# Will this change to a Trainium2 kernel pass its check?

The kernel runs 3 model parts in a row (bertl, mixerl, mpt1b) on the 8 cores of one Trainium2 chip. It is written with Tile and Bass and kept as a source tree under src/, which a build step joins into one file. The check builds it, runs it in the instruction-level simulator with the race detector on, and compares the outputs with a reference. The source before the change passes.

## The change

~~~diff
--- a/src/bertl/attention.py
+++ b/src/bertl/attention.py
@@ -89,29 +89,28 @@
     yield softmax.divide(k, sums[1], mix[:, :, 1, :], 6)
     softmax.send(k, 0)
     yield Done("mix0_sent")
-    yield Done("mix0", 3.5, 1.8)
+    yield Done("mix0", 2.0, 1.2)
 def owners(k):
     r = oproj.Rows(k, 0)
     yield qkv.augment(k, "q", 1, 128, 640)
-    for t in (1, 2, 3):
-        yield scores.one_tile(k, 1, scores.negated(k, 2), t)
-        if t == 1:
-            k.stream.catch_up(18, k.last_max, k.stream.EARLY)
-        yield k.warmer.step(3)
-        if t < 3:
-            yield k["rows"].spread(t - 1)
+    yield scores.one_tile(k, 1, scores.negated(k, 2), 1)
+    k.stream.catch_up(14, k.last_max, k.stream.EARLY)
+    yield k.warmer.step(3)
+    yield scores.one_tile(k, 1, scores.negated(k, 2), 2)
+    yield k["rows"].spread(0)
+    yield Need("mix0")
+    yield r.turn()
+    yield Idle("v")
+    for h in range(2):
+        yield scores.one_tile(k, 1, scores.negated(k, 2), 3 + h)
+        yield from r.half(h)
     k["columns_b"].flip()
     yield Step(pe=0.1, v=0.3, slack=0.3)
     yield Done("columns_b")
-    yield Need("mix0")
-    yield r.turn()
-    yield Idle("v")
-    yield scores.one_tile(k, 1, scores.negated(k, 2), 4)
-    for h in range(2):
-        yield from r.half(h)
     yield r.normalize()
     for h in range(2):
         yield scores.row(k, 2, (1, 5), h, "s", k.banks.misc)
+    yield k["rows"].spread(1)
     yield softmax.two_blocks(k, 0)
     yield softmax.two_blocks(k, 2)
     yield Idle("v")
--- a/src/bertl/ffn.py
+++ b/src/bertl/ffn.py
@@ -31,7 +31,7 @@
                 yield Done("part1_h2")
             if (n, h) == (1, 0):
                 put_off_down(k)
-                k.stream.catch_up(8, k.last_gelu, k.stream.EARLY)
+                k.stream.catch_up(12, k.last_gelu, k.stream.EARLY)
         yield Done(f"part{n}_up")
         for t in range(a, z):
             yield from down(k, "first", t, "vs")
@@ -50,7 +50,8 @@
     for t in range(4):
         if t == 2:
             yield Done("rest_half")
-            yield Need("delta_sent")
+        if t >= 2:
+            yield Need(("delta_sent", "h2_crit_sent")[t - 2])
         yield from down(k, "rest", t, "ss", 4)
     yield Need("m_crit_landed")
     yield send(k, "rest", 1, 2, 4, k["m_crit_landed"])
--- a/src/bertl/norm_m.py
+++ b/src/bertl/norm_m.py
@@ -23,7 +23,7 @@
     k.stream.catch_up(8, total.last, k.stream.EARLY)
     yield finish(k, "first", total, 96)
 def rest(k):
-    yield Need("m_crit_sent")
+    yield Need("m_rest_sent")
     total = None
     for t in range(4):
         if t % 2 == 0:
--- a/src/mixerl/channel_norm.py
+++ b/src/mixerl/channel_norm.py
@@ -11,14 +11,14 @@
     k["delta_in"].land()
     nc, x2, n = k.nc, k.keep("x2", k.buf("x2")), k.buf("nc")
     k.keep("x2_begun", nc.vector.tensor_tensor(out=x2, in0=k["y0_first"], in1=k["deltaR"].rearrange("p r c -> p (r c)"), op=ALU.add))
-    k.beside_channel_norm(k["x2_begun"])
+    k.warmer.emit(4, rhs=k["deltaR"].rearrange("p r c -> p (r c)")[:, :512])
     norm.normalize(k, n, x2, *norm.stats(k, x2, ROWS, EPS))
     yield Step(v=4.5)
     for i in range(2):
         dst = k.keep(f"h2_crit{i}", k.buf(f"h2_crit{i}"))
         k.keep(f"h2_crit{i}_in", rows_to_all(k, dst, n[i * OWN : (i + 1) * OWN, :]))
         yield Done(f"h2_crit{i}", 2.5, 1.2)
-    k.warmer.emit(8, rhs=n[:, :512])
+    yield Done("h2_crit_sent")
     ps, mine = flip(k, n, ROWS), k.keep("h2T_rest", k.buf("h2T_rest"))
     nc.vector.tensor_copy(out=mine, in_=ps[:, :, CRIT:])
     yield Step(pe=0.5, v=0.6)
@@ -26,6 +26,7 @@
     every = k.keep("h2_rest", k.buf("h2_rest"))
     arrival = to_all(k, every.rearrange("p r j t -> p r (j t)"), k["h2T_rest"].rearrange("p j t -> p (j t)"), after=after)
     k.keep("h2_rest_in", arrival)
+    k.behind_h2_rest()
 def residual(k):
     yield Need("h2_crit1")
     yield Idle("v")
--- a/src/schedule.py
+++ b/src/schedule.py
@@ -26,7 +26,7 @@
     first = lambda n, row, step, after=None: sent.append(
         Outgoing(k, k.buf(f"y0_all_first{n}"), k["y0_first"][32 * n : 32 * n + 32, :], y0, ((2, row, step),), after)
     )
-    k.beside_channel_norm = lambda begun: first(0, 1, 2, begun)
+    k.behind_h2_rest = lambda: first(0, 1, 2)
     yield Need("n3_sent")
     first(1, 0, 2)
     sent.append(Outgoing(k, k.buf("y1_all_crit"), k["y1_crit"], y1, ((2, 1, 2),)))
~~~

## Review

The diff reorders owners in src/bertl/attention.py, moving scores.one_tile 3 ahead of half 0 and tile 4 between the two r.half calls, both after r.turn, and moves columns_b flip after both halves. Which tiles, banks and waits do the surrounding lines of this file name?

~~~text
$ cat -n src/bertl/attention.py | sed -n '50,129p'
50	    yield from qkv.project(k, "k", 1, 0, 512, "v")
51	    yield flip_tile(k, 9)
52	    yield from qkv.project(k, "q", 1, 0, 128, "v")
53	    yield from qkv.project(k, "k", 1, 512, 128, "v")
54	    yield qkv.augment(k, "q", 1, 0, 128)
55	    yield qkv.augment(k, "k", 1, 0, 640)
56	    v1 = k.keep("v1_sums", k.banks.misc((128, 4, 128)))
57	    yield qkv.value_tile(k, 1, 0, v1)
58	    yield qkv.value_tile(k, 1, 1, v1)
59	    yield scores.tile_5(k, 0)
60	    yield qkv.value_tile(k, 1, 2, v1)
61	    yield qkv.value_tile(k, 1, 3, v1)
62	    yield qkv.values_out(k, 1, 0, 4, v1, "v")
63	    yield scores.tile_5(k, 1)
64	    last = k.banks.misc((128, 4, 128))
65	    yield qkv.value_tile(k, 1, 4, last)
66	    yield qkv.values_out(k, 1, 4, 1, last, "v")
67	    yield scores.row_5(k)
68	    yield Idle("v")
69	def weights(k):
70	    pT, pT5, mix = k.buf("pT"), k.buf("pT5"), k.keep("mix0", k.buf("mix0"))
71	    more, blocks, sums = between(k), len(softmax.BLOCKS), None
72	    for b in range(blocks):
73	        yield softmax.exponentials(k, b, pT)
74	        if b:
75	            yield softmax.weigh_block(k, sums, b - 1, pT)
76	        else:
77	            sums = [k.banks.single((128, 6, 65)) for _ in range(2)]
78	        yield from take(more, 1.0)
79	    yield from more
80	    queries = qkv.project(k, "q", 1, 128, 512)
81	    yield from take(queries, 1.4)
82	    yield softmax.tile_5(k, pT5, 0, 8)
83	    yield softmax.weigh_block(k, sums, blocks - 1, pT)
84	    yield from queries
85	    yield softmax.tile_5(k, pT5, 8, 10)
86	    softmax.weigh_5(k, sums, pT5, 0, 8)
87	    softmax.divide(k, sums[0], mix[:, :, 0, :], 6)
88	    softmax.weigh_5(k, sums, pT5, 8, 10)
89	    yield softmax.divide(k, sums[1], mix[:, :, 1, :], 6)
90	    softmax.send(k, 0)
91	    yield Done("mix0_sent")
92	    yield Done("mix0", 3.5, 1.8)
93	def owners(k):
94	    r = oproj.Rows(k, 0)
95	    yield qkv.augment(k, "q", 1, 128, 640)
96	    for t in (1, 2, 3):
97	        yield scores.one_tile(k, 1, scores.negated(k, 2), t)
98	        if t == 1:
99	            k.stream.catch_up(18, k.last_max, k.stream.EARLY)
100	        yield k.warmer.step(3)
101	        if t < 3:
102	            yield k["rows"].spread(t - 1)
103	    k["columns_b"].flip()
104	    yield Step(pe=0.1, v=0.3, slack=0.3)
105	    yield Done("columns_b")
106	    yield Need("mix0")
107	    yield r.turn()
108	    yield Idle("v")
109	    yield scores.one_tile(k, 1, scores.negated(k, 2), 4)
110	    for h in range(2):
111	        yield from r.half(h)
112	    yield r.normalize()
113	    for h in range(2):
114	        yield scores.row(k, 2, (1, 5), h, "s", k.banks.misc)
115	    yield softmax.two_blocks(k, 0)
116	    yield softmax.two_blocks(k, 2)
117	    yield Idle("v")
118	    yield r.turn_back()
119	    yield from r.share(0)
120	    yield from r.share(1)
121	    for b in (4, 6, 8):
122	        yield softmax.two_blocks(k, b)
123	    yield from softmax.end(k)
124	    yield from r.share(2)
125	def take(steps, microseconds):
126	    for x in steps:
127	        yield x
128	        microseconds -= getattr(x, "pe", 0.0)
129	        if microseconds < 0.5:
~~~

Those lines show that owners builds oproj.Rows at line 94 and calls r.turn, r.half and scores.one_tile, with Need("mix0") at line 106; which banks these calls take is not shown there. Following oproj.Rows from line 94: which PSUM banks does half take, and how long does it hold them?

~~~text
$ cat -n src/bertl/oproj.py | sed -n '1,75p'
1	from concourse import mybir
2	from src.bertl.config import EPS, FIRST, K_STEPS, OWNED, PARTS, REST, WIDTHS
3	from src.common import norm
4	from src.common.exchange import to_all
5	from src.common.flip import flip
6	from src.common.mm import chain_steps
7	from src.common.tokens import OWN
8	from src.common.weave import Done, Need, Step, mm
9	ALU = mybir.AluOpType
10	def column(c, tokens):
11	    return c.unsqueeze(2).broadcast_to([128, K_STEPS, tokens])
12	class Rows:
13	    def __init__(self, k, g):
14	        self.k, self.g, self.rows = k, g, OWNED[g]
15	    def turn(self):
16	        k, g, rows = self.k, self.g, self.rows
17	        k[f"mix{g}_in"].land()
18	        self.mixT = k.buf(f"mixT{g}")
19	        ps = flip(k, k[f"mixR{g}"].rearrange("p r f -> p (r f)"), rows)
20	        self.turned = k.nc.vector.tensor_tensor(out=self.mixT, in0=ps, in1=column(k["b_v"], rows), op=ALU.add)
21	        return Step(pe=0.5, v=0.15 + rows * 0.0084)
22	    def steps(self):
23	        k, g = self.k, self.g
24	        return [(k.consts.eye_ones[g], k[f"x_own{g}"])] + [(self.mixT[:, j, :], k["w_o"][:, j, :]) for j in range(K_STEPS)]
25	    def half(self, h):
26	        k, cols = self.k, slice(h * 512, (h + 1) * 512)
27	        if h == 0:
28	            self.halves, self.stats = [k.banks.single()[: self.rows, :] for _ in range(2)], norm.Stats(k, self.rows)
29	        yield from chain_steps(k, self.halves[h], [(lhs, rhs[:, cols]) for lhs, rhs in self.steps()], 512, 3)
30	        self.stats.add(self.halves[h])
31	        yield Step(v=0.7, slack=0.7)
32	    def normalize(self):
33	        k = self.k
34	        mean, rstd = self.stats.finish(EPS)
35	        self.n1 = k.buf(f"n1_{self.g}")
36	        for h, acc in enumerate(self.halves):
37	            norm.normalize(k, self.n1[:, h * 512 : (h + 1) * 512], acc, mean, rstd)
38	        return Step(v=2.7)
39	    def turn_back(self):
40	        self.normed = flip(self.k, self.n1, self.rows)
41	        return Step(pe=0.4)
42	    def share(self, n):
43	        k, (_, a, z), width = self.k, PARTS[n], WIDTHS[n]
44	        x1T, tmp = k.keep(f"x1T{n}", k.buf(f"x1T{n}")), k.buf(f"x1_tmp{n}")
45	        k.nc.vector.tensor_tensor(out=tmp, in0=self.normed[:, :, a * OWN : z * OWN], in1=column(k["g_a"], width), op=ALU.mult)
46	        k.nc.vector.tensor_tensor(out=x1T, in0=tmp, in1=column(k["b_a"], width), op=ALU.add)
47	        yield Step(pe=0.2, v=1.0)
48	        yield from publish(k, n, width)
49	class HalfRows(Rows):
50	    def project(self):
51	        k, n = self.k, self.rows
52	        self.acc, self.stats = k.banks.misc(), norm.Stats(k, 2 * n)
53	        for j, (lhs, rhs) in enumerate(self.steps()):
54	            for h in range(2):
55	                out = self.acc[h * n : (h + 1) * n, :]
56	                k.nc.tensor.matmul(out, lhsT=lhs, rhs=rhs[:, h * 512 : (h + 1) * 512], start=j == 0, stop=j == K_STEPS)
57	            if j % 3 == 2:
58	                yield Step(pe=mm(3, 512))
59	        self.stats.add(self.acc)
60	        yield Step(v=0.7, slack=0.7)
61	    def normalize(self):
62	        k, n, s = self.k, self.rows, self.stats
63	        k.nc.vector.tensor_copy(out=s.st[:n, 1, :], in_=s.st[n : 2 * n, 0, :])
64	        s.rows, s.n = n, 2
65	        s.finish(EPS)
66	        k.nc.vector.tensor_copy(out=s.mv[n : 2 * n, :], in_=s.mv[:n, :])
67	        self.n1 = k.buf(f"n1_{self.g}")
68	        norm.normalize(k, self.n1, self.acc, s.mv[:, 0:1], s.mv[:, 3:4])
69	        return Step(v=2.6)
70	    def turn_back(self):
71	        self.normed = flip(self.k, self.n1, 128, 4)
72	        return Step(pe=0.3)
73	    def share_all(self):
74	        k, n, parts = self.k, self.rows, len(REST)
75	        x1T, tmp = k.buf("x1T_rest"), k.buf("x1_tmp_rest")
~~~

Attention.py shows the banks being reached through k.banks.misc and k.banks.single. From k.banks at lines 56 and 77: who takes from each bank kind?

~~~text
$ grep -rnE 'banks\b|columns_b|"rows"|class .*Columns|class .*Rows' src
src/mpt1b/mlp.py:47:    ps, y2 = k.banks.single()[:ROWS, :width], k.buf(f"y2{c}")
src/mpt1b/fold.py:5:    yield Need("columns_b")
src/bertl/attention.py:12:    zeros = lambda: k.banks.pair()[:, 0, :]
src/bertl/attention.py:13:    for t, bank in enumerate((k.banks.misc, k.banks.misc, k.banks.single, k.banks.single)):
src/bertl/attention.py:29:    k.keep("v0_sums", k.banks.single((128, 4, 128)))
src/bertl/attention.py:42:    last = k.banks.single((128, 4, 128))
src/bertl/attention.py:48:        yield scores.row(k, 0, (0, 5), h, "v", k.banks.single)
src/bertl/attention.py:56:    v1 = k.keep("v1_sums", k.banks.misc((128, 4, 128)))
src/bertl/attention.py:64:    last = k.banks.misc((128, 4, 128))
src/bertl/attention.py:77:            sums = [k.banks.single((128, 6, 65)) for _ in range(2)]
src/bertl/attention.py:102:            yield k["rows"].spread(t - 1)
src/bertl/attention.py:103:    k["columns_b"].flip()
src/bertl/attention.py:105:    yield Done("columns_b")
src/bertl/attention.py:114:        yield scores.row(k, 2, (1, 5), h, "s", k.banks.misc)
src/bertl/scores.py:16:    banks = [k.banks.pair() for _ in range(HEADS)]
src/bertl/scores.py:18:        for h, ps in enumerate(banks):
src/bertl/scores.py:20:    for h, ps in enumerate(banks):
src/bertl/scores.py:25:    banks = [k.banks.pair() for _ in range(HEADS)]
src/bertl/scores.py:27:        for h, ps in enumerate(banks):
src/bertl/scores.py:29:    for h, ps in enumerate(banks):
src/bertl/scores.py:39:    banks = [k.banks.misc() for _ in range(HEADS)]
src/bertl/scores.py:40:    for h, ps in enumerate(banks):
src/bertl/scores.py:42:    for h, ps in enumerate(banks):
src/bertl/scores.py:48:    negm, ps = negated(k, 1), k.banks.misc((128, HEADS, 128), mybir.dt.bfloat16)
src/bertl/scores.py:54:    banks = [k.banks.pair() for _ in range(HEADS)]
src/bertl/scores.py:56:        for h, ps in enumerate(banks):
src/bertl/scores.py:58:    for h, ps in enumerate(banks):
src/bertl/loads.py:18:    k.keep("columns_b", Columns(k, "b", vectors, nc.gpsimd))
src/bertl/loads.py:20:    k.keep("rows", RowVectors(k, {**vectors, "row_bcd": w["mixerl_b_c0down"]}, nc.gpsimd))
src/bertl/softmax.py:9:    (h, r), ps = BLOCKS[b], k.banks.pair()
src/bertl/softmax.py:21:    ps = k.banks.pair()
src/bertl/softmax.py:41:    pT, ps = k.keep("pT_rest", k.buf("pT")) if b == 0 else k["pT_rest"], k.banks.pair()
src/bertl/softmax.py:49:        sums = k.banks.misc((128, 4, HEAD + 1))
src/bertl/qkv.py:21:    ps, w, xT = k.banks.misc(), k[f"w_{which}"], k[f"xT{seg}"]
src/bertl/oproj.py:12:class Rows:
src/bertl/oproj.py:28:            self.halves, self.stats = [k.banks.single()[: self.rows, :] for _ in range(2)], norm.Stats(k, self.rows)
src/bertl/oproj.py:49:class HalfRows(Rows):
src/bertl/oproj.py:52:        self.acc, self.stats = k.banks.misc(), norm.Stats(k, 2 * n)
src/schedule.py:18:    yield Need("columns_b")
src/common/flip.py:9:    ps = (bank or k.banks.misc)((128, blocks, rows), BF16)
(64 lines in all)
~~~

oproj.py:27-28 takes both halves with k.banks.single, and lines 36-37 still read them in normalize. From k.banks at line 28: how many slots have single, misc and pair?

~~~text
$ cat -n src/common/banks.py | sed -n '1,40p'
1	from concourse import mybir
2	BF16, F32 = mybir.dt.bfloat16, mybir.dt.float32
3	PAIRS, SINGLES, REST = 2, 2, 2
4	class Banks:
5	    def __init__(self, k):
6	        pool = lambda name, bufs: k.stack.enter_context(k.tc.psum_pool(name=name, bufs=bufs))
7	        self.pairs, self.singles, self.rest = pool("pairs", PAIRS), pool("singles", SINGLES), pool("rest", REST)
8	    def pair(self):
9	        return self.pairs.tile([128, 2, 512], F32, tag="pair", name="pair")
10	    def single(self, shape=(128, 512), dtype=F32):
11	        return self.singles.tile(list(shape), dtype, tag="single", name="single")
12	    def misc(self, shape=(128, 512), dtype=F32):
13	        return self.rest.tile(list(shape), dtype, tag="misc", name="misc")
~~~

The grep placed Need("columns_b") in src/mpt1b/fold.py:5 and src/schedule.py:18, while the diff moves its Done behind Need("mix0"). In schedule.py: who waits for columns_b?

~~~text
$ cat -n src/schedule.py | sed -n '1,80p'
1	from concourse import mybir
2	from src.bertl import attention, ffn as bffn, loads as bloads, norm_m, oproj, qkv
3	from src.common.outputs import Outgoing
4	from src.common.warm import Warmer
5	from src.common.weave import Alone, Done, Idle, Need, Weaver
6	from src.mixerl import channel_ffn, channel_norm, fold, loads as mloads, token_mix, token_norm
7	from src.mpt1b import fold as pfold, loads as ploads, mlp, norm as pnorm
8	ENGINES = {mybir.EngineType.PE, mybir.EngineType.Activation, mybir.EngineType.DVE, mybir.EngineType.SP}
9	def spine(k):
10	    yield from norm_m.first(k)
11	    yield from token_norm.lane(k)
12	    yield from token_mix.lane(k)
13	    yield from channel_norm.lane(k)
14	def tail(k):
15	    yield from channel_ffn.finish(k, "crit")
16	    yield from pnorm.lane(k)
17	def side_work(k):
18	    yield Need("columns_b")
19	    yield Need("mix1_sent")
20	    yield Idle("v")
21	    yield mloads.prepare(k)
22	    yield Idle("v")
23	    yield fold.fold(k)
24	def outputs(k):
25	    y0, y1, sent = k.outs[0], k.outs[1], []
26	    first = lambda n, row, step, after=None: sent.append(
27	        Outgoing(k, k.buf(f"y0_all_first{n}"), k["y0_first"][32 * n : 32 * n + 32, :], y0, ((2, row, step),), after)
28	    )
29	    k.beside_channel_norm = lambda begun: first(0, 1, 2, begun)
30	    yield Need("n3_sent")
31	    first(1, 0, 2)
32	    sent.append(Outgoing(k, k.buf("y1_all_crit"), k["y1_crit"], y1, ((2, 1, 2),)))
33	    first(2, 512, 1)
34	    yield Done("y0_out", 0, 8.7)
35	    yield Need("n3T")
36	    for x in sent:
37	        x.store()
38	    yield Need("m_rest_sent")
39	    yield Need("y0_rest")
40	    rest = Outgoing(k, k.buf("y0_all_rest"), k["y0_rest"], y0, ((4, 768, 1),))
41	    yield Done("y0_rest_out", 0, 5.7)
42	    yield Need("y1_rest")
43	    last = Outgoing(k, k.buf("y1_all_rest"), k["y1_rest"][32:, :], y1, ((2, 0, 2), (2, 512, 1)))
44	    yield Done("y1_out", 3.0, 5.7)
45	    rest.store()
46	    yield Need("p1")
47	    last.store()
48	    yield Need("y2_sent")
49	    for x in k["y2_sent"]:
50	        x.store()
51	def run(k):
52	    with k.tc.manual_schedule(engines=ENGINES):
53	        bloads.load_early(k)
54	        k.warmer = Warmer(k)
55	        qkv.make_room(k)
56	        k.warmer.emit(11)
57	        bloads.load_late(k)
58	        mloads.load_up(k)
59	        ploads.load_up(k)
60	        mloads.load_rest(k)
61	        Weaver(k.warmer).run([
62	            spine(k), tail(k), norm_m.rest(k), channel_ffn.finish(k, "rest"), outputs(k),
63	            Alone(attention.lane(k)), channel_ffn.crit(k), channel_norm.residual(k), mlp.turn(k), side_work(k), pfold.lane(k),
64	            oproj.rest(k), bffn.lane_first(k), bffn.send_half(k), bffn.lane_rest(k), channel_ffn.rest(k), mlp.lane(k),
65	        ])
~~~

The banks grep showed scores.py:16-58 taking pairs and misc banks. From scores.one_tile in the diff: which banks, engines and last_max does one_tile use, and does tile 4 depend on an order after tile 3?

~~~text
$ cat -n src/bertl/scores.py | sed -n '1,75p'
1	from concourse import mybir
2	from src.bertl.config import HEAD, HEADS, SEG
3	from src.common.weave import Step
4	ALU, AXIS = mybir.AluOpType, mybir.AxisListType
5	HALF, EARLY = SEG // 2, 512
6	def negated(k, n):
7	    name = f"negm{n}"
8	    return k[name] if name in k.kept else k.keep(name, k.buf("negm", n))
9	def score(k, seg, h, t, keys, out):
10	    rows = slice(h * HEAD, (h + 1) * HEAD)
11	    k.nc.tensor.matmul(out, lhsT=k[f"qT{seg}"][rows, t * 128 : (t + 1) * 128], rhs=k[f"kT{seg}"][rows, keys], start=True, stop=True)
12	def minus_max(k, out, scores, axis=AXIS.X):
13	    k.last_max = k.nc.vector.tensor_reduce(out=out, in_=scores, axis=axis, op=ALU.max, negate=True)
14	def two_tiles(k, t):
15	    mx = k["neg_parts"]
16	    banks = [k.banks.pair() for _ in range(HEADS)]
17	    for i in range(2):
18	        for h, ps in enumerate(banks):
19	            score(k, 0, h, t + i, slice(0, EARLY), ps[:, i, :])
20	    for h, ps in enumerate(banks):
21	        minus_max(k, mx[:, t : t + 2, h, 0], ps)
22	    return Step(pe=0.55, v=2.3, slack=1.2)
23	def last_keys(k):
24	    mx = k["neg_parts"]
25	    banks = [k.banks.pair() for _ in range(HEADS)]
26	    for t in range(4):
27	        for h, ps in enumerate(banks):
28	            score(k, 0, h, t, slice(EARLY, SEG), ps[:, 0, t * 128 : (t + 1) * 128])
29	    for h, ps in enumerate(banks):
30	        minus_max(k, mx[:, :, h, 1], ps[:, 0, :].rearrange("p (t c) -> p t c", t=4))
31	    return Step(pe=0.35, v=1.2, slack=0.7)
32	def join_parts(k):
33	    mx = k["neg_parts"]
34	    k.nc.vector.tensor_tensor(out=negated(k, 0)[:, :4, :], in0=mx[:, :, :, 0], in1=mx[:, :, :, 1], op=ALU.min)
35	    return Step(v=0.1)
36	def tile_5(k, part):
37	    mx = k["mx5"] if part else k.keep("mx5", k.buf("mx5"))
38	    a, z = ((EARLY, SEG), (0, EARLY))[part]
39	    banks = [k.banks.misc() for _ in range(HEADS)]
40	    for h, ps in enumerate(banks):
41	        score(k, 1, h, 0, slice(a, z), ps[:, : z - a])
42	    for h, ps in enumerate(banks):
43	        minus_max(k, mx[:, h, part : part + 1], ps[:, : z - a])
44	    if part:
45	        k.nc.vector.tensor_tensor(out=negated(k, 1)[:, 0, :], in0=mx[:, :, 0], in1=mx[:, :, 1], op=ALU.min)
46	    return Step(pe=0.3 if part else 0.1, v=1.4 if part else 0.4, slack=1.4)
47	def row_5(k):
48	    negm, ps = negated(k, 1), k.banks.misc((128, HEADS, 128), mybir.dt.bfloat16)
49	    for h in range(HEADS):
50	        k.nc.tensor.transpose(ps[HEAD : HEAD + 1, h, :], negm[:, 0, h : h + 1], k.consts.eye)
51	    k.nc.vector.tensor_copy(out=k["qA1"][HEAD : HEAD + 1, :, :128], in_=ps[HEAD : HEAD + 1, :, :])
52	    return Step(pe=0.15, v=0.35)
53	def one_tile(k, seg, negm, t):
54	    banks = [k.banks.pair() for _ in range(HEADS)]
55	    for r in range(2):
56	        for h, ps in enumerate(banks):
57	            score(k, seg, h, t, slice(r * HALF, (r + 1) * HALF), ps[:, r, :HALF])
58	    for h, ps in enumerate(banks):
59	        minus_max(k, negm[:, t, h : h + 1], ps[:, :, :HALF], AXIS.XY)
60	    return Step(pe=0.45, v=1.5, slack=0.8)
61	def row(k, which, tiles, h, who, bank):
62	    (a, z), ps, negm, seg = tiles, bank((128, SEG), mybir.dt.bfloat16), negated(k, which), min(which, 1)
63	    n = (z - a) * 128
64	    for t in range(a, z):
65	        k.nc.tensor.transpose(ps[HEAD : HEAD + 1, (t - a) * 128 : (t - a + 1) * 128], negm[:, t, h : h + 1], k.consts.eye)
66	    src, dst = ps[HEAD : HEAD + 1, :n], k[f"qA{seg}"][HEAD : HEAD + 1, h, a * 128 : z * 128]
67	    cost = {who: 0.15 + n / 1000}
68	    k.nc.vector.tensor_copy(out=dst, in_=src) if who == "v" else k.nc.scalar.copy(out=dst, in_=src)
69	    return Step(pe=0.07 * (z - a), slack=0.6, **cost)
~~~

The diff touches the names of columns and rows, h2_crit_sent, behind_h2_rest, m_rest_sent, the old beside_channel_norm and stream.catch_up. Where over src/ are they defined, signalled and needed?

~~~text
$ grep -rnE 'h2_crit_sent|behind_h2_rest|beside_channel|m_rest_sent|m_crit_sent|delta_sent|def spread|def flip|def catch_up|rest_half|"rest_down|y0_all_first|h2_rest|n3_sent|x2_begun' src
src/mpt1b/norm.py:11:    yield Done("n3_sent")
src/bertl/norm_m.py:26:    yield Need("m_crit_sent")
src/bertl/norm_m.py:36:    yield Need("n3_sent")
src/bertl/inputs.py:15:def flip_tile(k, t, bank=None):
src/bertl/plan.py:57:    **{f"y0_all_first{n}": Buf((128, 2, 1024), ("tok", "mffn", "mffn")[n], "end") for n in range(3)},
src/bertl/ffn.py:52:            yield Done("rest_half")
src/bertl/ffn.py:53:            yield Need("delta_sent")
src/bertl/ffn.py:59:    yield Need("rest_half")
src/schedule.py:27:        Outgoing(k, k.buf(f"y0_all_first{n}"), k["y0_first"][32 * n : 32 * n + 32, :], y0, ((2, row, step),), after)
src/schedule.py:29:    k.beside_channel_norm = lambda begun: first(0, 1, 2, begun)
src/schedule.py:30:    yield Need("n3_sent")
src/schedule.py:38:    yield Need("m_rest_sent")
src/common/flip.py:4:def flip_tiles(k, every, out):
src/common/flip.py:8:def flip(k, src, rows, blocks=8, strided=False, bank=None):
src/common/stream.py:33:    def catch_up(self, n, after, used=LATE):
src/common/rows.py:8:    def spread(self, i):
src/common/columns.py:13:    def flip(self):
src/mixerl/plan.py:25:    "h2_rest": Buf((128, 8, 8, ROWS - CRIT), T, Y),
src/mixerl/channel_ffn.py:16:    yield Done("h2_rest_sent")
src/mixerl/channel_ffn.py:17:    yield Done("h2_rest", 3.0, 6.5)
src/mixerl/channel_ffn.py:27:    yield Done("m_crit_sent")
src/mixerl/channel_ffn.py:35:    yield Need("h2_rest")
src/mixerl/channel_ffn.py:36:    k["h2_rest_in"].land()
src/mixerl/channel_ffn.py:37:    hid, every = k.keep("hid2_rest", k.buf("hid2_rest")), k["h2_rest"]
src/mixerl/channel_ffn.py:45:    yield Done("m_rest_sent")
src/mixerl/channel_norm.py:13:    k.keep("x2_begun", nc.vector.tensor_tensor(out=x2, in0=k["y0_first"], in1=k["deltaR"].rearrange("p r c -> p (r c)"), op=ALU.add))
src/mixerl/channel_norm.py:14:    k.beside_channel_norm(k["x2_begun"])
src/mixerl/channel_norm.py:26:    every = k.keep("h2_rest", k.buf("h2_rest"))
src/mixerl/channel_norm.py:28:    k.keep("h2_rest_in", arrival)
src/mixerl/token_mix.py:33:    yield Done("delta_sent")
~~~

banks.py:3 gives two single slots and two misc slots. schedule.py:18 waits for columns_b in side_work. scores.py:54-59 shows one_tile using pairs, each tile writing its own negm entry. With both singles held by the halves until normalize, which bank does Columns.flip, found at columns.py:13, take in between?

~~~text
$ cat -n src/common/columns.py | sed -n '1,30p'
1	from concourse import mybir
2	from src.common.stream import Load, issue
3	class Columns:
4	    def __init__(self, k, group, vectors, engine):
5	        self.k, self.raw, self.cols, self.at = k, k.buf(f"rows_{group}"), k.buf(f"cols_{group}"), 0
6	        loads = []
7	        for name, v in vectors.items():
8	            n = v.shape[0] // 128
9	            k.keep(name, self.cols[:, self.at : self.at + n])
10	            loads.append(Load(self.raw[self.at : self.at + n, :], v.rearrange("(j p) -> j p", p=128)))
11	            self.at += n
12	        issue(k, loads, engine)
13	    def flip(self):
14	        k, n = self.k, self.at
15	        ps = k.banks.single((128, 1024), mybir.dt.bfloat16)
16	        k.nc.tensor.transpose(ps[:, :n], self.raw[:n, :], k.consts.eye[:n, :n])
17	        k.nc.vector.tensor_copy(out=self.cols[:, :n], in_=ps[:, :n])
~~~

columns.py:15 shows Columns.flip taking a single, the kind that both halves fill. It writes the cols that hold the named vectors. Following the constructor call named by the grep at loads.py:18: which vectors lie in columns_b, and is b_v, read by turn at oproj.py:20, one of them?

~~~text
$ cat -n src/bertl/loads.py | sed -n '1,50p'
1	from src.bertl.config import GROUPS, OWNED
2	from src.bertl.inputs import load_first, load_rest
3	from src.common.columns import Columns
4	from src.common.rows import RowVectors
5	from src.common.stream import Load, by_partition, by_rows, issue
6	from src.common.tokens import OWN, own_rows
7	def load_early(k):
8	    w, nc = k.ins, k.nc
9	    x = load_first(k)
10	    wq, wk, wv = (by_partition(k, f"w_{n}", w[f"bertl_w_{n}"]) for n in "qkv")
11	    issue(k, x[:4] + wq + wk + x[4:] + wv)
12	    k.keep("columns_a", Columns(k, "a", {n: w[f"bertl_{n}"] for n in ("b_q", "b_k", "b_v")}, nc.scalar))
13	    load_rest(k)
14	def load_late(k):
15	    w, nc = k.ins, k.nc
16	    vectors = {n: w[f"bertl_{n}"] for n in ("b_up", "g_a", "b_a", "b_down")}
17	    vectors |= {"b_tu": w["mixerl_b_tu0"], "g_c": w["mixerl_g_c0"], "b_c": w["mixerl_b_c0"], "b_cup": w["mixerl_b_c0up"], "g_p": w["mpt1b_g_m"]}
18	    k.keep("columns_b", Columns(k, "b", vectors, nc.gpsimd))
19	    vectors = {"row_gm": w["bertl_g_m"], "row_bm": w["bertl_b_m"], "row_gt": w["mixerl_g_t0"], "row_bt": w["mixerl_b_t0"]}
20	    k.keep("rows", RowVectors(k, {**vectors, "row_bcd": w["mixerl_b_c0down"]}, nc.gpsimd))
21	    issue(k, by_rows(k, "w_o", w["bertl_w_o"], 2))
22	    issue(k, by_rows(k, "w_up", w["bertl_w_up"]) + by_rows(k, "w_down", w["bertl_w_down"]))
23	def load_own(k):
24	    pid = k.nc.gpsimd.partition_id()
25	    for g, tiles in enumerate(GROUPS):
26	        t, n = k.keep(f"x_own{g}", k.buf(f"x_own{g}")), OWNED[g]
27	        own = [Load(t[i * OWN : (i + 1) * OWN, :], own_rows(k.ins["bertl_x"], tile, pid)) for i, tile in enumerate(range(*tiles))]
28	        issue(k, own + [Load(t[n : n + 1, :], k.ins["bertl_b_o"][:].partition_broadcast(1))], k.nc.gpsimd)
~~~

loads.py:12 puts b_v in columns_a, so turn does not read the later flip; g_a and b_a of columns_b are read in share. The open point is the third single of columns.py:15 behind two live halves of oproj.py:28. How does a full Tile pool free a slot when a later instruction still reads the old tile?

~~~text
$ grep -rnE '(oldest|release|rotat|recycl|slot|bufs).*(tile|wait|read|deadlock|free)' docs
(library or docs, not printed)
~~~

The docs search pointed to 02-tile.md lines 206 and 246: a tile's release depends on all its accessors (246), and in a manually ordered region the kernel must be written in an order that can be carried out; the page's case is an instruction whose pool slot is freed by nothing but an instruction written behind it on its own engine, where the compile stops with a deadlock (206). From norm.normalize and stats.finish at oproj.py:34-37: on which engine do they run, compared with the vector copy of columns.py:17?

~~~text
$ cat -n src/common/norm.py | sed -n '1,60p'
1	from concourse import mybir
2	F32 = mybir.dt.float32
3	ALU = mybir.AluOpType
4	CHUNK = 512
5	STATS = 1.7
6	class Stats:
7	    def __init__(self, k, rows):
8	        self.k, self.rows, self.n = k, rows, 0
9	        self.st, self.mv = k.turn("bn_stats"), k.turn("bn_mv")
10	    def add(self, x):
11	        self.k.last_stats = self.k.nc.vector.bn_stats(out=self.st[: self.rows, self.n, :], in_=x)
12	        self.n += 1
13	    def finish(self, eps):
14	        k, nc, mv = self.k, self.k.nc, self.mv[: self.rows, :]
15	        nc.vector.bn_aggr(out=mv[:, 0:2], in_=self.st[: self.rows, : self.n, :])
16	        nc.vector.tensor_scalar(out=mv[:, 2:3], in0=mv[:, 1:2], scalar1=eps, scalar2=None, op0=ALU.add)
17	        k.last_power = nc.gpsimd.tensor_tensor(out=mv[:, 3:4], in0=mv[:, 2:3], in1=k.consts.minus_half[: self.rows, :], op=ALU.pow)
18	        return mv[:, 0:1], mv[:, 3:4]
19	def stats(k, v, rows, eps):
20	    s = Stats(k, rows)
21	    for c in range(0, v.shape[1], CHUNK):
22	        s.add(v[:, c : c + CHUNK])
23	    return s.finish(eps)
24	def normalize(k, out, v, mean, rstd):
25	    k.nc.vector.tensor_scalar(out=out, in0=v, scalar1=mean, scalar2=rstd, op0=ALU.subtract, op1=ALU.mult)
26	def affine(k, out, v, mean, rstd, gain, bias, tmp):
27	    k.nc.vector.scalar_tensor_tensor(out=tmp, in0=v, scalar=mean, in1=gain, op0=ALU.subtract, op1=ALU.mult)
28	    k.nc.vector.scalar_tensor_tensor(out=out, in0=tmp, scalar=rstd, in1=bias, op0=ALU.mult, op1=ALU.add)
~~~

norm.py:25 runs normalize on vector, the engine of the copy at columns.py:17, so the normalize that frees the half stands behind that copy. Still open is the new Need("m_rest_sent") of norm_m.rest, whose Done the grep placed at channel_ffn.py:45. What must come before that Done in channel_ffn, and does it name anything from norm_m.rest?

~~~text
$ cat -n src/mixerl/channel_ffn.py | sed -n '1,70p'
1	from concourse import mybir
2	from src.common.exchange import to_owners
3	from src.common.ffn import down_unit, up_unit
4	from src.common.flip import flip
5	from src.common.reduce import OwnerSum
6	from src.common.weave import Done, Need, Only, Step
7	from src.mixerl import channel_norm
8	from src.mixerl.config import CRIT, HIDDEN_TILES, K_STEPS, ROWS
9	TILES = {"crit": (0, 2), "rest": (2, 6)}
10	def crit(k):
11	    hid, part, turned = (k.keep(f"{b}_crit", k.buf(f"{b}_crit")) for b in ("hid2", "part2", "h2T"))
12	    yield Need("h2_crit0")
13	    yield Only(True)
14	    yield from turn(k, 0, turned)
15	    channel_norm.send_rest(k, k.last_turned)
16	    yield Done("h2_rest_sent")
17	    yield Done("h2_rest", 3.0, 6.5)
18	    for i in range(2):
19	        for h in range(HIDDEN_TILES):
20	            rhs, out = lambda j: turned[:, i, j, :], hid[:, h, i : i + 1, :]
21	            yield from up_unit(k, k["w_cup"], h, 128, rhs, K_STEPS, out, "p (i t) -> p i t", dict(i=1), k["b_fold"])
22	        if i == 0:
23	            yield from turn(k, 1, turned)
24	        yield from down(k, "crit", i, "vs", 8)
25	        yield send(k, "crit", i, i + 1, 2.3)
26	    yield Only(False)
27	    yield Done("m_crit_sent")
28	def turn(k, i, turned):
29	    yield Need(f"h2_crit{i}")
30	    k[f"h2_crit{i}_in"].land()
31	    k.last_turned = k.nc.vector.tensor_copy(out=turned[:, i, :, :], in_=flip(k, k[f"h2_crit{i}"][:, 0, :], 128))
32	    k.warmer.emit(3 * (i == 0))
33	    yield Step(pe=0.55, v=0.75)
34	def rest(k):
35	    yield Need("h2_rest")
36	    k["h2_rest_in"].land()
37	    hid, every = k.keep("hid2_rest", k.buf("hid2_rest")), k["h2_rest"]
38	    k.keep("part2_rest", k.buf("part2_rest"))
39	    for h in range(HIDDEN_TILES):
40	        rhs, out = lambda j: every[:, :, j, :], hid[:, h, :, :].rearrange("p i (r q) -> p r i q", q=16)
41	        yield from up_unit(k, k["w_cup"], h, 512, rhs, K_STEPS, out, "p (r i q) -> p r i q", dict(r=8, q=16), k["b_fold"], 4)
42	    for t in range(4):
43	        yield from down(k, "rest", t, "ss", 4)
44	    yield send(k, "rest", 0, 4, 3.0)
45	    yield Done("m_rest_sent")
46	def down(k, which, t, who, each):
47	    hid, part = k[f"hid2_{which}"], k[f"part2_{which}"]
48	    return down_unit(k, k["w_cdown"], lambda j: hid[:, j, t, :], HIDDEN_TILES, 0, part[:, t, :], who, each)
49	def send(k, which, a, z, lag):
50	    rcv = k.keep(f"rcv2_{which}{a}", k.buf(f"rcv2_{which}{a}"))
51	    k.keep(f"rs2_{which}{a}", to_owners(k, rcv, k[f"part2_{which}"][:, a:z, :], "R (S q) i c -> S (R q) i c", q=16))
52	    return Done(f"m_{which}{z - 1}", lag, 1.5 * (z - a))
53	def finish(k, which):
54	    a, z = TILES[which]
55	    lo, hi = (0, CRIT) if which == "crit" else (CRIT, ROWS)
56	    yield Need("x2")
57	    yield Need(f"m_{which}{0 if which == 'crit' else z - a - 1}")
58	    total = OwnerSum(k, hi, z - a)
59	    for t in range(z - a):
60	        if which == "crit":
61	            yield Need(f"m_{which}{t}")
62	            k[f"rs2_crit{t}"].land()
63	        elif t == 0:
64	            k["rs2_rest0"].land()
65	        yield total.add_tile(lo // 16 + t, k[f"rcv2_crit{t}"][:, 0, :] if which == "crit" else k["rcv2_rest0"][:, t, :])
66	    if which == "crit":
67	        k.keep("m_crit_landed", total.last)
68	        yield Done("m_crit_landed")
69	    y1 = k.keep(f"y1_{which}", k.buf(f"y1_{which}"))
70	    k.nc.vector.tensor_tensor(out=y1, in0=total.value(), in1=k["x2"][:hi, :], op=mybir.AluOpType.add)
~~~

The last lines answer the question in part: m_rest_sent follows the h2_rest work and the down units of channel_ffn.rest, and nothing in channel_ffn.py:34-45 names norm_m.rest. Whether the lanes behind h2_rest wait elsewhere was not read, so that stays open. The decisive hazard is the slot order of the single banks. Does the build refuse the changed kernel with a cycle of waits?

## Verdict

1. The change moves columns_b.flip() in owners from before both halves to after both r.half calls and before r.normalize.
2. banks.py:3 and 11 give two single slots. oproj.py:28 takes both for the halves, and normalize (oproj.py:36-37) still reads them.
3. Before, flip's single (columns.py:15) was written and copied out (line 17) ahead of both halves, so its slot could be freed for them.
4. Now flip asks for a third single. The oldest slot is half 0, whose last reader is normalize, a vector instruction (norm.py:25), written after flip. The transpose at columns.py:16 needs the slot, the vector copy at line 17 needs the transpose, and under the manual schedule (schedule.py:52, DVE in ENGINES) normalize stands behind that copy. This closes a cycle through PE and vector. The Tile page (02-tile.md:206) asks for a written order that can run, and this one cannot.
5. b_v lies in columns_a (loads.py:12), so turn before the flip is no bad read. g_a and b_a are read in share, after it. one_tile takes pairs (scores.py:54), and the entries of tiles 1 to 4 of negm are written before scores.row.
6. Open: the new Need of h2_crit_sent and m_rest_sent, the y0_all_first0 send and its buffer, the catch_up counts, and the bank of spread. These weigh less than step 4, which holds without them.

Forecast: deadlock.

## The check

~~~text
tile_stack_bertl_mixerl_mpt1b.py: 49 modules, 1668 lines
E   concourse.bass_interp.DeadlockException: Deadlock detected!
E   Tile single_889 (needed by I-890, InstMatmult from src/common/columns.py:16) is waiting for a slot of tag 'single' (without tag= or offset=, a tile's tag is its name) of pool 'singles' (bufs=2); all of that tag's slots are held by single_857, single_858.
E   If the tiles on a line above must be live at the same time, raise bufs= for their tag or give some of them another tag.
Core 0 deadlocked waiting for tile slot single_889 (space=PSUM, bytes=262144, tag=Some("single_singles_101")) in I-890
(cores stuck: [0]; every core's waits and its program are in check.log)
1 failed
~~~

## Finding the cause

The build stopped at single_889 of columns.py:16, with both single slots held by single_857 and single_858, which fits the cycle traced above. From owners at attention.py:93 and the sums taken at line 77: does attention.lane run weights wholly before owners, so that the sums are done when an earlier flip asks for a single?

~~~text
$ cat -n src/bertl/attention.py | sed -n '1,49p'
1	from src.bertl import oproj, qkv, scores, softmax
2	from src.bertl.inputs import flip_tile
3	from src.bertl.loads import load_own
4	from src.common.order import behind
5	from src.common.weave import Done, Idle, Need, Step
6	def lane(k):
7	    yield from project_first(k)
8	    yield from maxima(k)
9	    yield from weights(k)
10	    yield from owners(k)
11	def project_first(k):
12	    zeros = lambda: k.banks.pair()[:, 0, :]
13	    for t, bank in enumerate((k.banks.misc, k.banks.misc, k.banks.single, k.banks.single)):
14	        yield flip_tile(k, t, bank)
15	        yield k.warmer.step(3, zeros)
16	    yield qkv.vectors(k)
17	    yield from qkv.project(k, "q", 0, 0, 512)
18	    yield from qkv.project(k, "k", 0, 0, 512)
19	    yield flip_tile(k, 4)
20	    k.keep("neg_parts", k.buf("mx"))
21	    yield scores.two_tiles(k, 0)
22	    yield from qkv.project(k, "q", 0, 512, 128)
23	    yield from qkv.project(k, "k", 0, 512, 128)
24	def maxima(k):
25	    for which in "qk":
26	        yield qkv.augment(k, which, 0, 0, 640)
27	    with behind(k, [k.last_copy.ins]):
28	        load_own(k)
29	    k.keep("v0_sums", k.banks.single((128, 4, 128)))
30	    yield flip_tile(k, 5)
31	    yield qkv.value_tile(k, 0, 0, k["v0_sums"])
32	    yield scores.two_tiles(k, 2)
33	    yield flip_tile(k, 6)
34	    yield qkv.value_tile(k, 0, 1, k["v0_sums"])
35	    yield flip_tile(k, 7)
36	    yield scores.last_keys(k)
37	    yield qkv.value_tile(k, 0, 2, k["v0_sums"])
38	    yield flip_tile(k, 8)
39	    yield scores.one_tile(k, 0, scores.negated(k, 0), 4)
40	    yield qkv.value_tile(k, 0, 3, k["v0_sums"])
41	    yield qkv.values_out(k, 0, 0, 4, k["v0_sums"], "s")
42	    last = k.banks.single((128, 4, 128))
43	    yield qkv.value_tile(k, 0, 4, last)
44	    yield qkv.values_out(k, 0, 4, 1, last, "s")
45	    yield scores.join_parts(k)
46	    yield Idle("v")
47	    for h in range(2):
48	        yield scores.row(k, 0, (0, 5), h, "v", k.banks.single)
49	def between(k):
~~~

The moved spread(1) now follows normalize, while spread(0) still comes before the halves. From def spread, which the grep placed at src/common/rows.py:8: which bank and engines does spread use?

~~~text
$ cat -n src/common/rows.py | sed -n '1,30p'
1	from src.common.stream import Load, issue
2	from src.common.weave import Step, mm
3	PARTS = 96
4	class RowVectors:
5	    def __init__(self, k, vectors, engine):
6	        self.k, self.names, self.raw = k, list(vectors), k.buf("raw_rows")
7	        issue(k, [Load(self.raw[i : i + 1, :], v.rearrange("(o d) -> o d", o=1)) for i, v in enumerate(vectors.values())], engine)
8	    def spread(self, i):
9	        k, n, name = self.k, len(self.names), self.names[i]
10	        out, pick = k.keep(name, k.buf(name)), k.consts.eye[:n, i : i + 1].broadcast_to([n, PARTS])
11	        for h in range(2):
12	            ps, cols = k.banks.misc(), slice(h * 512, (h + 1) * 512)
13	            k.nc.tensor.matmul(ps[:PARTS, :], lhsT=pick, rhs=self.raw[:, cols], start=True, stop=True)
14	            k.nc.scalar.copy(out=out[:PARTS, cols], in_=ps[:PARTS, :])
15	        return Step(pe=mm(2, 512), s=1.2, slack=1.2)
~~~

attention.py:6-10 shows weights before owners in one generator, and lines 87 and 89 read the sums before owners starts. rows.py:12-14 shows that spread takes misc and copies on scalar, so it takes no single. Does the kernel build and run with the flip ahead of the halves?

The message names tile single_889, taken by Columns.flip (columns.py:15) for its transpose at line 16; both slots of pool singles (banks.py:3) are held by single_857 and single_858, likely the two halves of oproj.py:28. The change to attention.py puts k["columns_b"].flip() after both r.half calls and before r.normalize. Half 0 is freed only after normalize (oproj.py:37, vector in norm.py:25), which is written after the vector copy of columns.py:17. That copy needs the transpose, the transpose needs the slot, and the slot needs normalize, which is behind the copy in the manual order. With the flip before Need("mix0"), its slot is asked for before the halves are allocated and its copy is written ahead of them, as in the source before the change.

~~~diff
--- a/src/bertl/attention.py
+++ b/src/bertl/attention.py
@@ -98,15 +98,15 @@
     yield k.warmer.step(3)
     yield scores.one_tile(k, 1, scores.negated(k, 2), 2)
     yield k["rows"].spread(0)
+    k["columns_b"].flip()
+    yield Step(pe=0.1, v=0.3, slack=0.3)
+    yield Done("columns_b")
     yield Need("mix0")
     yield r.turn()
     yield Idle("v")
     for h in range(2):
         yield scores.one_tile(k, 1, scores.negated(k, 2), 3 + h)
         yield from r.half(h)
-    k["columns_b"].flip()
-    yield Step(pe=0.1, v=0.3, slack=0.3)
-    yield Done("columns_b")
     yield r.normalize()
     for h in range(2):
         yield scores.row(k, 2, (1, 5), h, "s", k.banks.misc)
~~~

The deadlock on the single slots should be gone, since flip takes its slot before the halves do. The kernel likely builds and passes; what stays open is the new order of h2_crit_sent, m_rest_sent and the later y0_all_first0 send, whose lanes were not fully read.

~~~text
tile_stack_bertl_mixerl_mpt1b.py: 49 modules, 1668 lines
Relative error of output 0 in the simulator: 4.077e-03
Relative error of output 1 in the simulator: 5.290e-03
Relative error of output 2 in the simulator: 6.012e-03
1 passed
~~~

The fix was run again with one part left out at a time (lines of the changed kernel):
- src/bertl/attention.py:101: needed; without it: E   KeyError: 'b_td'
- src/bertl/attention.py:107: needed; without it: E   concourse.bass_interp.DeadlockException: Deadlock detected!

## Why

The changed src/bertl/attention.py called the columns_b flip after both r.half calls and before r.normalize. Pool singles has two slots (src/common/banks.py:3), and src/bertl/oproj.py:28 takes one for each half. The flip asks for another (src/common/columns.py:15). Normalize, on vector, still reads the halves and is written after the flip's vector copy (line 17); that copy needs the transpose (line 16), which needs a slot. The build stopped on single_889, with single_857 and single_858 holding both slots; that these are the halves is inferred from the source. With the flip moved ahead of Need("mix0"), the check passed; with only the removal at line 107 left out, it deadlocked again.

In these runs, a flip taking a single between the halves and their normalize deadlocked the build, while the flip written only before the halves held.

Read before the verdict: src/bertl/attention.py:50-129, src/bertl/oproj.py:1-75, src/common/banks.py:1-40, src/schedule.py:1-80, src/bertl/scores.py:1-75, src/common/columns.py:1-30, src/bertl/loads.py:1-50, src/common/norm.py:1-60, src/mixerl/channel_ffn.py:1-70.
